# Will this change to a Trainium2 kernel pass its check?

The kernel runs 3 model parts in a row (tinystar, lstm, stablelm) on the 8 cores of one Trainium2 chip. It is written with Tile and Bass and kept as a source tree under src/, which a build step joins into one file. The check builds it, runs it in the instruction-level simulator with the race detector on, and compares the outputs with a reference. The source before the change passes.

## The change

~~~diff
--- a/src/schedule.py
+++ b/src/schedule.py
@@ -6,9 +6,9 @@
 from src.lstm import load as l_load, plan as l_plan, project as l_project, start as l_start, step as l_step
 from src.lstm.config import PAIR, PARTS, STEPS
 from src.stablelm import inputs as s_inputs, load as s_load, plan as s_plan, project as s_project, qkv as s_qkv, rope, score, soft, value
-from src.stablelm.config import CHUNKS, HELD, K as K_BLOCKS, LOADS, TURNS
+from src.stablelm.config import CHUNKS, HELD, K as K_BLOCKS, LOADS, SCORES, TURNS, VALUES
 from src.tinystar import attend, ffn, finish, load as t_load, plan as t_plan, project as t_project, qkv as t_qkv
-from src.tinystar.config import LAYERS, P, RUN
+from src.tinystar.config import DOWN_EARLY, DOWN_PARTS, LAYERS, P, RUN
 STAGES = ["setup"] + [f"t{i}.{s}" for i in range(LAYERS) for s in ("norm", "qkv", "attend", "proj", "ffn")]
 STAGES += ["hand"] + [f"l{s}" for s in range(STEPS)] + ["svalue", "sproj", "end"]
 def all_spans():
@@ -34,32 +34,30 @@
             k.stream.hold(every)
             for part in ("o", "up"):
                 t_load.weights(k, layer, part)
+            if layer == 1:
+                l_load.weights(k)
+            t_load.weights(k, layer, "down", range(0, DOWN_EARLY))
+            if layer == 0:
+                s_load.weights(k)
+            else:
+                ahead.loads("t1", None)
             qz, out = t_qkv.queries(k, layer, hT)
             warm.products(k, WARM_EXCHANGE, 6, out)
             keys, values = t_qkv.spread(k, every)
-            if layer == 0:
-                ahead.load(0)
-                ahead.load(1)
-            else:
-                l_load.weights(k)
             mixT = attend.attend(k, qz, keys, values)
-            t_load.weights(k, layer, "down")
+            t_load.weights(k, layer, "down", range(DOWN_EARLY, DOWN_PARTS))
             if layer == 0:
                 for part in ("kv", "q"):
                     t_load.weights(k, 1, part)
-                s_load.weights(k)
             out = t_project.attention_out(k, layer, mixT)
             warm.products(k, WARM_NORM, 4, out)
             hT = t_qkv.normed(k, layer, 1, 5)
             out = ffn.ffn(k, layer, hT)
             if layer + 1 < LAYERS:
                 warm.products(k, WARM_NORM, 4, out)
-            if layer == 0:
+            if layer == 1:
                 with k.tc.issue_after(k.mark.ins):
-                    ahead.turn(0)
-                    ahead.turn(1)
-            else:
-                ahead.load(2)
+                    ahead.turns("t1")
     return finish.rounded(k)
 def lstm(k, y0, y0T, between):
     slots = {n: flat(k.arena.tile(f"l_xT{n[1]}"), 2) for n in ("x1", "x2")}
@@ -74,14 +72,15 @@
         for s in range(STEPS):
             if s % PAIR == 0:
                 banks = l_step.input_parts(k, s)
-            between.loads(s, states[s] if s == 1 else None)
+            if s != HELD:
+                between.loads(s, states[s] if s == 1 else None)
             if s == 2:
                 l_project.step_rows(k, 1, states[2])
                 s_inputs.gather(k)
             l_step.state_part(k, s, banks, states[s])
             mine, twice = l_step.cell(k, s, banks, twice)
             states.append(l_step.spread(k, s, mine))
-            if s == 0:
+            if s == 3:
                 between.y0 = k.exchange.to_first("y0", y0[:])
             if s not in (0, 2):
                 l_project.step_rows(k, s - 1, states[s])
@@ -106,39 +105,43 @@
     def turn(self, chunk):
         s_load.turn(self.k, chunk, self.raw.pop(chunk))
     def loads(self, s, arrived):
-        if s == HELD and arrived is None:
-            return
-        if arrived is not None and s <= HELD:
+        if arrived is not None:
             self.k.stream.hold(arrived)
         for chunk in LOADS.get(s, ()):
             self.load(chunk)
+    def turns(self, s):
+        for chunk in TURNS.get(s, ()):
+            self.turn(chunk)
     def step(self, s):
         k = self.k
         if s == 2:
             self.hT = s_qkv.normed(k)
-        if s == 4:
+        if s == 3:
             ps = s_qkv.start(k)
             s_qkv.products(k, ps, self.hT, range(K_BLOCKS))
             self.qkv = s_qkv.rows(k, ps)
             rope.turn(k, self.qkv)
             self.qd = score.columns(k, self.qkv)
             score.new_key(k, self.qkv)
+        if s == 4:
+            self.ps = score.start(k)
+        if s in SCORES:
+            for c in range(*SCORES[s]):
+                score.past(k, self.ps, self.qd, c)
         if s == 5:
-            self.ps = score.start(k)
-            for c in range(CHUNKS - 1):
-                score.past(k, self.ps, self.qd, c)
-        if s == 6:
-            score.past(k, self.ps, self.qd, CHUNKS - 1)
             self.p = soft.softmax(k, score.stored(k, self.ps))
             self.new_ps = value.new_part(k, self.qkv)
             self.pd = value.columns(k, self.p)
-        for chunk in TURNS.get(s, ()):
-            self.turn(chunk)
+        if s == 6:
+            self.ps = value.start(k)
+        if s in VALUES:
+            for c in range(*VALUES[s]):
+                value.past(k, self.ps, self.pd, c)
+        self.turns(s)
 def stablelm(k, begun):
-    ps = value.start(k)
-    for c in range(CHUNKS):
-        value.past(k, ps, begun.pd, c)
-    return value.mix(k, ps, begun.new_ps)
+    for c in range(VALUES[STEPS - 1][1], CHUNKS):
+        value.past(k, begun.ps, begun.pd, c)
+    return value.mix(k, begun.ps, begun.new_ps)
 def run(tc, ctx, kit):
     k = kit
     k.arena = Arena(tc, ctx, all_spans(), STAGES)
--- a/src/stablelm/config.py
+++ b/src/stablelm/config.py
@@ -13,7 +13,9 @@
 CHUNKS = SEQS // CHUNK
 RAWS = 3
 TURN = 4
-LOADS = {0: (3,), 1: (4,), 2: (5, 6), 3: (7, 8), 5: (9, 10, 11, 12, 13), 6: (14, 15)}
-TURNS = {0: (2,), 1: (3,), 2: (4,), 4: (5, 6), 5: (7,)}
+LOADS = {"t1": (0, 1, 2), 0: (3,), 1: (4,), 2: (5, 6), 3: (7, 8), 4: (9, 10, 11, 12, 13), 6: (14, 15)}
+TURNS = {"t1": (0, 1, 2), 1: (3,), 2: (4,), 3: (5, 6), 4: (7,)}
 HELD = 2
+SCORES = {4: (0, 4), 5: (4, 8)}
+VALUES = {6: (0, 4), 7: (4, 7)}
 
--- a/src/stablelm/plan.py
+++ b/src/stablelm/plan.py
@@ -1,30 +1,30 @@
 from src.common import norm, params
 from src.common.arena import Span
 from src.common.kit import BF16, CORES, F32
-from src.stablelm.config import CHUNK, CHUNKS, HALF, HEAD, HI, K, LO, LOADS, OWN, OWN_WIDTH, P, PAST, RAWS, ROT, SEQS, TURNS
+from src.stablelm.config import CHUNK, CHUNKS, HALF, HEAD, HI, K, LO, LOADS, OWN, OWN_WIDTH, P, PAST, RAWS, ROT, SCORES, SEQS, TURNS
 PARAM_ROWS = 2 * K
 def spans():
     z = "end"
-    out = norm.spans("s", HALF, "l3", "l3") + params.spans("s", PARAM_ROWS, "hand", "hand", "l3")
+    out = norm.spans("s", HALF, "l2", "l2") + params.spans("s", PARAM_ROWS, "hand", "hand", "l2")
     out += [
-        Span("s_w_qkv", [P, K, 3 * OWN_WIDTH], BF16, "t0.ffn", "l4"),
+        Span("s_w_qkv", [P, K, 3 * OWN_WIDTH], BF16, "t0.attend", "l3"),
         Span("s_w_o", [P, K, OWN_WIDTH], BF16, "l7", z),
-        Span("s_b_qkv", [1, 3 * OWN_WIDTH], BF16, "hand", "l4"),
-        Span("s_turn", [P, 2 * ROT], BF16, "hand", "l4"),
+        Span("s_b_qkv", [1, 3 * OWN_WIDTH], BF16, "hand", "l3"),
+        Span("s_turn", [P, 2 * ROT], BF16, "hand", "l3"),
         Span("s_x", [P, CORES, P], BF16, "hand", z),
         Span("s_x_own", [P, OWN_WIDTH], BF16, "l2", z),
-        Span("s_hT", [P, K, P], BF16, "l3", "l4"),
-        Span("s_qkv", [P, 3 * OWN_WIDTH], F32, "l4", "l6"),
-        Span("s_rot", [P, 4, 2 * OWN, ROT], F32, "l4", "l4"),
-        Span("s_q", [P, OWN_WIDTH], BF16, "l4", "l4"),
-        Span("s_prod", [P, OWN_WIDTH], F32, "l4", "l4"),
-        Span("s_qd", [P, SEQS, 2, OWN], BF16, "hand", "l6"),
-        Span("s_new", [P, 8, OWN], F32, "l4", "l6"),
-        Span("s_sT", [P, SEQS * OWN], F32, "l6", "l6"),
-        Span("s_p", [P, LO, OWN, HI], BF16, "l6", "l6"),
-        Span("s_e", [P, OWN, LO, HI], F32, "l6", "l6"),
+        Span("s_hT", [P, K, P], BF16, "l2", "l3"),
+        Span("s_qkv", [P, 3 * OWN_WIDTH], F32, "l3", "l5"),
+        Span("s_rot", [P, 4, 2 * OWN, ROT], F32, "l3", "l3"),
+        Span("s_q", [P, OWN_WIDTH], BF16, "l3", "l3"),
+        Span("s_prod", [P, OWN_WIDTH], F32, "l3", "l3"),
+        Span("s_qd", [P, SEQS, 2, OWN], BF16, "hand", "l5"),
+        Span("s_new", [P, 8, OWN], F32, "l3", "l5"),
+        Span("s_sT", [P, SEQS * OWN], F32, "l5", "l5"),
+        Span("s_p", [P, LO, OWN, HI], BF16, "l5", "l5"),
+        Span("s_e", [P, OWN, LO, HI], F32, "l5", "l5"),
         Span("s_pd", [P, SEQS, LO, OWN], BF16, "hand", "svalue"),
-        Span("s_pv", [P, OWN_WIDTH], BF16, "l6", "l6"),
+        Span("s_pv", [P, OWN_WIDTH], BF16, "l5", "l5"),
         Span("s_mixT", [P, 2, P], BF16, "svalue", "svalue"),
         Span("s_mix_half", [P, 2, P], F32, "svalue", "svalue"),
         Span("s_odd", [HEAD, SEQS, OWN], F32, "svalue", "svalue"),
@@ -32,10 +32,11 @@
         Span("s_y2", [P, OWN_WIDTH], BF16, "sproj", z),
         Span("s_y2_all", [P, CORES, OWN_WIDTH], BF16, "l7", z),
     ]
-    turned = {0: "t0.ffn", 1: "t0.ffn"} | {c: f"l{s}" for s, chunks in TURNS.items() for c in chunks}
-    come = {c: f"l{s}" for s, chunks in LOADS.items() for c in chunks}
-    out += [Span(f"s_k{i}", [P, CHUNK, LO * HEAD], BF16, turned[i], "l5" if i < CHUNKS - 1 else "l6") for i in range(CHUNKS)]
-    out += [Span(f"s_raw{i}", [P, CHUNK, LO * HEAD], BF16, "t0.attend" if i < 2 else "t1.ffn", ("l4", "l5", "l4")[i]) for i in range(RAWS)]
+    stage = lambda s: s if isinstance(s, str) else f"l{s}"
+    turned = {c: {"t1": "t1.ffn"}.get(s, stage(s)) for s, chunks in TURNS.items() for c in chunks}
+    come = {c: {"t1": "t1.attend"}.get(s, stage(s)) for s, chunks in LOADS.items() for c in chunks}
+    out += [Span(f"s_k{i}", [P, CHUNK, LO * HEAD], BF16, turned[i], "l4" if i < SCORES[4][1] else "l5") for i in range(CHUNKS)]
+    out += [Span(f"s_raw{i}", [P, CHUNK, LO * HEAD], BF16, come[i], ("l3", "l4", "l3")[i]) for i in range(RAWS)]
     out += [Span(f"s_v{i}", [P, CHUNK, LO * HEAD], BF16, come[CHUNKS + i], "svalue") for i in range(CHUNKS)]
     return out
 
--- a/src/tinystar/config.py
+++ b/src/tinystar/config.py
@@ -8,5 +8,7 @@
 SCALE, EPS = 0.125, 1e-5
 MASKED = -1e30
 UP_COLS, DOWN_ROWS = 512, 4
+DOWN_PARTS = KH // DOWN_ROWS
+DOWN_EARLY = 2
 NORM_CHUNK = 384
 
--- a/src/tinystar/load.py
+++ b/src/tinystar/load.py
@@ -38,7 +38,7 @@
     k.nc.gpsimd.memset(k.arena.tile("t_qz")[:], 0.0)
     k.nc.gpsimd.memset(k.arena.tile("t_values")[:], 1.0)
     peak.constants(k)
-def weights(k, layer, part):
+def weights(k, layer, part, which=None):
     w = lambda name: k.ins[f"tinystar_w_{name}"][layer]
     by_k = lambda ap: ap.rearrange("(k p) n -> p k n", p=P)
     by_p = lambda ap: ap.rearrange("(p k) n -> p k n", p=P)
@@ -53,6 +53,6 @@
         for i in range(HIDDEN // UP_COLS):
             s.ring(f"up{layer}{i}", [P, KW, UP_COLS], (None, by_p(w("up"))[:, :, i * UP_COLS : (i + 1) * UP_COLS]))
     if part == "down":
-        for i in range(KH // DOWN_ROWS):
+        for i in which:
             s.ring(f"down{layer}{i}", [P, DOWN_ROWS, WIDTH], (None, by_k(w("down"))[:, i * DOWN_ROWS : (i + 1) * DOWN_ROWS, :]))
 
~~~

## Review

The diff moves several weight loads earlier in src/schedule.py, moves the loads of chunks 0 and 1 from layer 0 to layer 1, and calls ahead.loads("t1", None) and ahead.turns("t1"). Starting from its first hunk: in which order do the layers hold, load, attend and turn, and where is the object named between used?

~~~text
$ cat -n src/schedule.py | sed -n '14,93p'
14	def all_spans():
15	    return consts.spans("setup", "end") + warm.spans("setup", "l7") + stream.spans("setup", "t1.ffn") + t_plan.spans() + l_plan.spans() + s_plan.spans()
16	WARM_NORM, WARM_EXCHANGE = 12, 12
17	def flat(tile, lead):
18	    names = " ".join("abc"[: len(tile.shape) - lead])
19	    return tile[:].rearrange(f"p r {names} -> p r ({names})") if len(tile.shape) > 3 else tile[:]
20	def tinystar(k, ahead):
21	    x_in = t_load.tokens(k)
22	    t_load.norms(k)
23	    t_load.weights(k, 0, "kv")
24	    k.stream.hold(x_in[P - RUN :])
25	    t_load.weights(k, 0, "q")
26	    t_load.vectors(k)
27	    with k.exchange.session({f"kv{i}": k.arena.tile(f"t_kv_all{i}")[:] for i in range(LAYERS)}):
28	        for layer in range(LAYERS):
29	            hT = t_qkv.normed(k, layer, 0, 7, x_in if layer == 0 else None)
30	            every = t_qkv.keys_values(k, layer, hT)
31	            if layer == 0:
32	                t_load.mask(k)
33	                t_load.blanks(k)
34	            k.stream.hold(every)
35	            for part in ("o", "up"):
36	                t_load.weights(k, layer, part)
37	            qz, out = t_qkv.queries(k, layer, hT)
38	            warm.products(k, WARM_EXCHANGE, 6, out)
39	            keys, values = t_qkv.spread(k, every)
40	            if layer == 0:
41	                ahead.load(0)
42	                ahead.load(1)
43	            else:
44	                l_load.weights(k)
45	            mixT = attend.attend(k, qz, keys, values)
46	            t_load.weights(k, layer, "down")
47	            if layer == 0:
48	                for part in ("kv", "q"):
49	                    t_load.weights(k, 1, part)
50	                s_load.weights(k)
51	            out = t_project.attention_out(k, layer, mixT)
52	            warm.products(k, WARM_NORM, 4, out)
53	            hT = t_qkv.normed(k, layer, 1, 5)
54	            out = ffn.ffn(k, layer, hT)
55	            if layer + 1 < LAYERS:
56	                warm.products(k, WARM_NORM, 4, out)
57	            if layer == 0:
58	                with k.tc.issue_after(k.mark.ins):
59	                    ahead.turn(0)
60	                    ahead.turn(1)
61	            else:
62	                ahead.load(2)
63	    return finish.rounded(k)
64	def lstm(k, y0, y0T, between):
65	    slots = {n: flat(k.arena.tile(f"l_xT{n[1]}"), 2) for n in ("x1", "x2")}
66	    slots |= {f"state{s}": k.arena.tile(f"l_state{s}")[:] for s in range(1, STEPS + 1)}
67	    slots |= {"x3": k.arena.tile("s_x")[:], "y0": finish.buffer(k), "y10": l_project.buffer(k)}
68	    with k.exchange.session(slots), by_hand(k, "PE", "DVE", "ACT", "POOL"):
69	        l_start.inputs(k, y0T)
70	        twice = l_start.state(k)
71	        l_start.own_block(k)
72	        k.stream.hold(slots["x2"])
73	        states = [k.arena.tile("l_state0")[:]]
74	        for s in range(STEPS):
75	            if s % PAIR == 0:
76	                banks = l_step.input_parts(k, s)
77	            between.loads(s, states[s] if s == 1 else None)
78	            if s == 2:
79	                l_project.step_rows(k, 1, states[2])
80	                s_inputs.gather(k)
81	            l_step.state_part(k, s, banks, states[s])
82	            mine, twice = l_step.cell(k, s, banks, twice)
83	            states.append(l_step.spread(k, s, mine))
84	            if s == 0:
85	                between.y0 = k.exchange.to_first("y0", y0[:])
86	            if s not in (0, 2):
87	                l_project.step_rows(k, s - 1, states[s])
88	            between.step(s)
89	            if s < 2:
90	                warm.products(k, WARM_EXCHANGE, 7)
91	            if s == 2:
92	                between.loads(HELD, slots["x3"])
93	            if s == 5:
~~~

The printed lines show k.stream.hold(every) at line 34, then loads in program order, with layer 0 previously loading chunks 0 and 1 at 41-42. stream.spans at line 15 and k.stream.hold at 34 need their definitions. What else follows line 93, in particular the class the last hunk edits?

~~~text
$ cat -n src/schedule.py | sed -n '93,172p'
93	            if s == 5:
94	                finish.store(k, between.y0)
95	            if s == PARTS[0][1]:
96	                between.y1 = l_project.send(k, 0)
97	        l_project.step_rows(k, STEPS - 1, states[STEPS])
98	class Between:
99	    def __init__(self, k):
100	        self.k, self.raw = k, {}
101	    def load(self, chunk):
102	        if chunk < CHUNKS:
103	            self.raw[chunk] = s_load.keys(self.k, chunk)
104	        else:
105	            s_load.values(self.k, chunk - CHUNKS)
106	    def turn(self, chunk):
107	        s_load.turn(self.k, chunk, self.raw.pop(chunk))
108	    def loads(self, s, arrived):
109	        if s == HELD and arrived is None:
110	            return
111	        if arrived is not None and s <= HELD:
112	            self.k.stream.hold(arrived)
113	        for chunk in LOADS.get(s, ()):
114	            self.load(chunk)
115	    def step(self, s):
116	        k = self.k
117	        if s == 2:
118	            self.hT = s_qkv.normed(k)
119	        if s == 4:
120	            ps = s_qkv.start(k)
121	            s_qkv.products(k, ps, self.hT, range(K_BLOCKS))
122	            self.qkv = s_qkv.rows(k, ps)
123	            rope.turn(k, self.qkv)
124	            self.qd = score.columns(k, self.qkv)
125	            score.new_key(k, self.qkv)
126	        if s == 5:
127	            self.ps = score.start(k)
128	            for c in range(CHUNKS - 1):
129	                score.past(k, self.ps, self.qd, c)
130	        if s == 6:
131	            score.past(k, self.ps, self.qd, CHUNKS - 1)
132	            self.p = soft.softmax(k, score.stored(k, self.ps))
133	            self.new_ps = value.new_part(k, self.qkv)
134	            self.pd = value.columns(k, self.p)
135	        for chunk in TURNS.get(s, ()):
136	            self.turn(chunk)
137	def stablelm(k, begun):
138	    ps = value.start(k)
139	    for c in range(CHUNKS):
140	        value.past(k, ps, begun.pd, c)
141	    return value.mix(k, ps, begun.new_ps)
142	def run(tc, ctx, kit):
143	    k = kit
144	    k.arena = Arena(tc, ctx, all_spans(), STAGES)
145	    k.stream, k.exchange, k.params = Stream(k), Exchange(k), {}
146	    k.consts = consts.Consts(k)
147	    warm.clear(k)
148	    begun = Between(k)
149	    y0, y0T = tinystar(k, begun)
150	    s_load.vectors(k)
151	    score.clear(k)
152	    lstm(k, y0, y0T, begun)
153	    last = {"y11": k.arena.tile("l_y1_all")[:], "y2": k.arena.tile("s_y2_all")[:], "mixT": flat(k.arena.tile("s_mixT_all"), 2)}
154	    with k.exchange.session(last):
155	        s_load.out_weight(k)
156	        l_project.store(k, 0, begun.y1)
157	        mixT = stablelm(k, begun)
158	        y1 = l_project.send(k, 1)
159	        l_project.store(k, 1, y1)
160	        s_project.output(k, mixT)
~~~

Line 34 of src/schedule.py holds the stream on a gathered tile and line 15 calls stream.spans, and the diff reorders loads that are queued behind that hold. Where are hold, ring and Arena's tile defined, and which callers in src/ use the stream?

~~~text
$ grep -rnE 'def (hold|ring|tile|load|tokens|turn|spans|weights|past|start|new_part|columns)\b|stream\.|class (Arena|Stream|Span)|\bs\.(ring|take|load)' src
src/tinystar/peak.py:7:def spans(first, last):
src/tinystar/mix.py:22:def turn(k, pair, mixed, mixT):
src/tinystar/grid.py:7:def tokens(i):
src/tinystar/grid.py:17:def weights(p, i, c, h):
src/tinystar/project.py:19:    w = [k.stream.take(f"o{layer}{half}") for half in range(2)]
src/tinystar/plan.py:9:def spans():
src/tinystar/ffn.py:12:        w = k.stream.take(f"up{layer}{c}")
src/tinystar/ffn.py:21:        w = k.stream.take(f"down{layer}{c}")
src/tinystar/load.py:13:def tokens(k):
src/tinystar/load.py:41:def weights(k, layer, part):
src/tinystar/load.py:47:        s.ring(f"kv{layer}", [P, 2, KW, HEAD], (0, by_p(w("k"))), (1, by_p(w("v"))))
src/tinystar/load.py:51:            s.ring(f"{part}{layer}{half}", [P, KW // 2, WIDTH], (None, view[:, half * KW // 2 : (half + 1) * KW // 2, :]))
src/tinystar/load.py:54:            s.ring(f"up{layer}{i}", [P, KW, UP_COLS], (None, by_p(w("up"))[:, :, i * UP_COLS : (i + 1) * UP_COLS]))
src/tinystar/load.py:57:            s.ring(f"down{layer}{i}", [P, DOWN_ROWS, WIDTH], (None, by_k(w("down"))[:, i * DOWN_ROWS : (i + 1) * DOWN_ROWS, :]))
src/tinystar/qkv.py:14:    w = k.stream.take(f"kv{layer}")
src/tinystar/qkv.py:24:    w = [k.stream.take(f"q{layer}{half}") for half in range(2)]
src/schedule.py:15:    return consts.spans("setup", "end") + warm.spans("setup", "l7") + stream.spans("setup", "t1.ffn") + t_plan.spans() + l_plan.spans() + s_plan.spans()
src/schedule.py:24:    k.stream.hold(x_in[P - RUN :])
src/schedule.py:34:            k.stream.hold(every)
src/schedule.py:72:        k.stream.hold(slots["x2"])
src/schedule.py:101:    def load(self, chunk):
src/schedule.py:106:    def turn(self, chunk):
src/schedule.py:112:            self.k.stream.hold(arrived)
src/common/params.py:4:def spans(group, count, first, mid, last):
src/common/norm.py:4:def spans(prefix, width, first, last):
src/common/warm.py:4:def spans(first, last):
src/common/arena.py:13:class Span:
src/common/arena.py:42:class Arena:
src/common/arena.py:50:    def tile(self, name):
src/common/stream.py:6:def spans(first, last):
src/common/stream.py:10:class Stream:
src/common/stream.py:15:    def hold(self, arrived):
src/common/stream.py:17:    def load(self, tile, *parts):
src/common/stream.py:29:    def ring(self, name, shape, *parts):
src/common/consts.py:4:def spans(first, last):
src/common/exchange.py:36:        with self.k.tc.issue_after(self.k.stream.last):
src/lstm/plan.py:7:def spans():
src/lstm/load.py:4:def weights(k):
src/lstm/load.py:9:        s.load(tile, *[(tile[:, :, g, :], view[:, :, g, mine, :].rearrange("p k c n -> p k (c n)")) for g in range(GATES)])
src/lstm/load.py:11:    whole = lambda name, src: s.load(a.tile(name), (a.tile(name)[:], src))
(57 lines in all)
~~~

The class at 98 is Between, and loads takes chunks from LOADS. The search put hold, load and ring in src/common/stream.py at 15, 17 and 29. How does ring pick a buffer, and what does hold make later loads wait for?

~~~text
$ cat -n src/common/stream.py | sed -n '1,50p'
1	from src.common.arena import Span
2	from src.common.kit import BF16
3	from src.common.order import behind
4	SLOTS, SLOT_ELEMS = 10, 3072
5	DEPTH = 3
6	def spans(first, last):
7	    return [Span(f"ring{i}", [128, SLOT_ELEMS], BF16, first, last) for i in range(SLOTS)]
8	def corner(ap):
9	    return ap[(slice(0, 1),) * len(ap.shape)]
10	class Stream:
11	    def __init__(self, k):
12	        self.k, self.live, self.gate, self.last = k, {}, None, None
13	        self.slots = self.loads = 0
14	        self.sems = [k.tc.alloc_semaphore(f"stream{i}") for i in range(DEPTH)]
15	    def hold(self, arrived):
16	        self.gate = arrived
17	    def load(self, tile, *parts):
18	        k, sem = self.k, self.sems[self.loads % DEPTH]
19	        if self.gate is not None:
20	            k.nc.gpsimd.tensor_copy(out=corner(tile[:]), in_=corner(self.gate))
21	            self.gate = None
22	        with k.tc.tile_critical(name=f"load{self.loads}", done={(sem, 16 * len(parts)): [tile[:]]}) as section:
23	            for out, src in parts:
24	                k.nc.sync.dma_start(out=out, in_=src).then_inc(sem, 16)
25	        if self.last is not None:
26	            behind(k, section, self.last, "stream order")
27	        self.last = section
28	        self.loads += 1
29	    def ring(self, name, shape, *parts):
30	        tile = self.k.arena.fresh(f"ring{self.slots % SLOTS}", shape, BF16)
31	        self.slots += 1
32	        self.load(tile, *[(tile[:] if cut is None else tile[:, cut], src) for cut, src in parts])
33	        self.live[name] = tile
34	    def take(self, name):
35	        return self.live.pop(name)
~~~

stream.py 29-33 gives buffer number slots modulo 10 and line 26 orders each load behind the previous, so a claim made before an older reader matters; whether it overfills was not shown. The diff claims s_w_qkv and s_raw before t_qkv.queries, while spans name t0.attend and t1.attend. Starting from Arena at line 42: when may two spans share bytes, and when does tile make a tile on them?

~~~text
$ cat -n src/common/arena.py | sed -n '1,80p'
1	import random
2	import concourse.bass as bass
3	from concourse import mybir
4	SBUF_LIMIT = 192 * 1024
5	BANK_BYTES = 2048
6	ALIGN = 64
7	WIDTH = {mybir.dt.float32: 4, mybir.dt.int32: 4, mybir.dt.uint32: 4, mybir.dt.bfloat16: 2}
8	def per_partition(shape, dtype):
9	    n = WIDTH[dtype]
10	    for d in shape[1:]:
11	        n *= d
12	    return n
13	class Span:
14	    def __init__(self, name, shape, dtype, first, last, at=None):
15	        self.name, self.shape, self.dtype = name, list(shape), dtype
16	        self.first, self.last, self.at = first, last, at
17	        self.bytes = -(-per_partition(shape, dtype) // ALIGN) * ALIGN
18	def lay(order, live):
19	    done, found = [], {}
20	    for s in order:
21	        a, b = live[s.name]
22	        at = s.at or 0
23	        for lo, hi in sorted((found[o.name], found[o.name] + o.bytes) for o in done if live[o.name][0] <= b and a <= live[o.name][1]):
24	            if at + s.bytes <= lo:
25	                break
26	            assert s.at is None or hi <= at, f"{s.name} is pinned on used bytes"
27	            at = max(at, hi)
28	        found[s.name] = at
29	        done.append(s)
30	    return found, max(found[s.name] + s.bytes for s in order)
31	def place(spans, stages):
32	    index = {s: i for i, s in enumerate(stages)}
33	    live = {s.name: (index[s.first], index[s.last]) for s in spans}
34	    shake, best = random.Random(1), None
35	    for n in range(400):
36	        weight = {s.name: s.bytes * shake.uniform(1 - n / 400, 1) for s in spans}
37	        found, top = lay(sorted(spans, key=lambda s: (s.at is None, -weight[s.name], live[s.name][0])), live)
38	        best = min(best or (top, found), (top, found), key=lambda x: x[0])
39	        if best[0] <= SBUF_LIMIT:
40	            return best[1]
41	    raise AssertionError(f"the plan takes {best[0]} bytes of a partition, {SBUF_LIMIT} are there")
42	class Arena:
43	    def __init__(self, tc, ctx, spans, stages):
44	        assert len({s.name for s in spans}) == len(spans), "two spans share a name"
45	        self.spans = {s.name: s for s in spans}
46	        self.offsets = place(spans, stages)
47	        self.sbuf = ctx.enter_context(tc.tile_pool(name="arena", bufs=1))
48	        self.psum = ctx.enter_context(tc.tile_pool(name="banks", bufs=1, space=bass.MemoryType.PSUM))
49	        self.made, self.count = {}, 0
50	    def tile(self, name):
51	        if name not in self.made:
52	            s = self.spans[name]
53	            self.made[name] = self.sbuf.tile(s.shape, s.dtype, name=name, tag=name, offset=self.offsets[name])
54	        return self.made[name]
55	    def fresh(self, name, shape=None, dtype=None):
56	        s = self.spans[name]
57	        self.count += 1
58	        shape, dtype = shape or s.shape, dtype or s.dtype
59	        assert per_partition(shape, dtype) <= s.bytes, f"{name}: {shape} does not fit"
60	        label = f"{name}_{self.count}"
61	        return self.sbuf.tile(list(shape), dtype, name=label, tag=label, offset=self.offsets[name])
62	    def bank(self, number, shape, dtype=mybir.dt.float32):
63	        self.count += 1
64	        n = per_partition(shape, dtype)
65	        assert number * BANK_BYTES + n <= 8 * BANK_BYTES
66	        label = f"bank{number}_{self.count}"
67	        return self.psum.tile(list(shape), dtype, name=label, tag=label, offset=number * BANK_BYTES)
~~~

arena.py 23-29 lets two spans share bytes when their stages do not overlap, and tile at 50-54 makes the pool's tile at the first call for a name, at a fixed offset. Hazard: s_w_qkv, s_raw or the lstm weights claimed before queries may lie on a tile that queries or spread still use and whose span ends at qkv. Which spans does src/tinystar/plan.py, listed by the last search, end at t0.qkv or t1.qkv?

~~~text
$ cat -n src/tinystar/plan.py | sed -n '1,60p'
1	from src.common import norm, params
2	from src.common.arena import Span
3	from src.common.kit import BF16, CORES, F32
4	from src.tinystar import grid, peak
5	from src.tinystar.config import BLOCKS, CHUNKS, KH, KW, LAYERS, P, RUN, WIDTH
6	from src.tinystar.mix import SUMMED
7	FIRST, LAST, END = "t0.norm", "t1.ffn", "hand"
8	PARAM_ROWS = LAYERS * KW + LAYERS * KH + LAYERS
9	def spans():
10	    a, z = "setup", LAST
11	    out = norm.spans("t", WIDTH, FIRST, z) + params.spans("t", PARAM_ROWS, a, "t0.norm", z)
12	    out += [
13	        Span("t_x_in", [P, WIDTH], BF16, a, "t0.norm"),
14	        Span("t_x", [P, WIDTH], F32, a, END),
15	        Span("t_core", [P, 1], F32, a, a),
16	        Span("t_order", [P, CHUNKS, RUN], F32, a, a),
17	        Span("t_mask", [P, CHUNKS, RUN], BF16, a, z),
18	        Span("t_norms_in", [P, 4, LAYERS, KW], BF16, a, "t0.norm"),
19	        Span("t_norms", [P, 4, LAYERS, KW], F32, a, z),
20	        Span("t_bias", [1, 2 * LAYERS * WIDTH], BF16, a, z),
21	        Span("t_hT", [P, KW, P], BF16, FIRST, z),
22	        Span("t_qz", [P, KW, 2, P], BF16, a, z),
23	        Span("t_kv", [P, P], BF16, FIRST, z),
24	        Span("t_keys", [P, BLOCKS, CHUNKS, P], BF16, FIRST, z),
25	        Span("t_vT", [P, BLOCKS, CHUNKS, P], BF16, FIRST, z),
26	        Span("t_values", [P, BLOCKS, CHUNKS, SUMMED], BF16, a, z),
27	        Span("t_mixT", [P, KW, P], BF16, FIRST, z),
28	        Span("t_hidT", [P, KH, P], BF16, FIRST, z),
29	        Span("t_y0", [P, WIDTH], BF16, END, "l7"),
30	        Span("t_y0T", [P, BLOCKS, KW, RUN], BF16, END, END),
31	    ]
32	    out += [Span(f"t_kv_all{i}", [P, CORES, P], BF16, a, f"t{i}.attend") for i in range(LAYERS)]
33	    for i in range(2):
34	        out += [Span(f"t_p{i}", [P, grid.TOTAL], BF16, FIRST, z), Span(f"t_recip{i}", [P, 2], F32, FIRST, z), Span(f"t_mix{i}", [P, P], BF16, FIRST, z)]
35	    out += peak.spans(FIRST, z)
36	    return out
~~~

src/tinystar/plan.py 13-32 ends t_x_in, t_norms_in and t_core before qkv, t_kv_all at its layer's attend, so s_raw and s_w_qkv starting at attend miss it. Open from the diff: PSUM banks, since score.start moves to step 4 and value.start to step 6; ring counts; k.mark. Which bank numbers are taken where, and what are the constants?

~~~text
$ grep -rnE '\.bank\(|k\.mark|mark = |^(HIDDEN|KH|KW|WIDTH|KH,|UP_COLS|PAIR|PARTS|STEPS|BANK|BANKS|[A-Z_, ]*(HIDDEN|KH|BANK|STEPS)[A-Z_, ]*) ?=|Span\("l_w|Span\(f"l_w' src
src/tinystar/mix.py:9:    bank = a.bank(6 + pair % 2, [P, 512])
src/tinystar/config.py:2:TOKENS, WIDTH, HEADS, HEAD, HIDDEN, LAYERS = 1024, 768, 12, 64, 3072, 2
src/tinystar/config.py:3:KW, KH = WIDTH // P, HIDDEN // P
src/tinystar/project.py:20:    ps = k.arena.bank(0, [P, WIDTH])
src/tinystar/finish.py:8:    ps = a.bank(5, [P, WIDTH], BF16)
src/tinystar/ffn.py:9:    rows = a.bank(6, [P, WIDTH])
src/tinystar/ffn.py:13:        ps = a.bank(c % 4, [P, per, P])
src/tinystar/attend.py:8:        ps = k.arena.bank(3 * (pair % 2) + b, [128, cols])
src/tinystar/qkv.py:7:    ps = a.bank(bank, [P, WIDTH], BF16)
src/tinystar/qkv.py:15:    ps = a.bank(2, [P, P])
src/tinystar/qkv.py:25:    ps = a.bank(0, [P, KW, P])
src/tinystar/qkv.py:44:    ps = a.bank(3, [P, BLOCKS, CHUNKS, HEAD], BF16)
src/schedule.py:58:                with k.tc.issue_after(k.mark.ins):
src/common/params.py:21:        ps = a.bank(bank, [P, total], BF16)
src/common/norm.py:28:        k.mark = nc.vector.tensor_scalar(out=out[:, i, :], in0=ps[:, s * P : (s + 1) * P], scalar1=gain[:, i : i + 1], scalar2=bias[:, i : i + 1], op0=ALU.mult, op1=ALU.add)
src/common/warm.py:9:    zeros, ps = k.arena.tile("zeros"), k.arena.bank(bank, [P, COLS])
src/common/arena.py:5:BANK_BYTES = 2048
src/common/arena.py:7:WIDTH = {mybir.dt.float32: 4, mybir.dt.int32: 4, mybir.dt.uint32: 4, mybir.dt.bfloat16: 2}
src/lstm/step.py:7:        ps = a.bank(b, [P, len(gates), PAIR * SEQS])
src/lstm/config.py:2:STEPS, SEQS, WIDTH, GATES = 8, 96, 1024, 4
src/lstm/config.py:6:PARTS = ((0, 6), (6, 8))
src/lstm/config.py:10:BANKS = ((G, I), (F,), (O,))
src/lstm/config.py:11:PAIR = 2
src/lstm/start.py:25:    ps = a.bank(7, [P, K + 2, SEQS], BF16)
src/lstm/project.py:5:    ps = a.bank(3, [SEQS, P])
src/lstm/plan.py:9:        Span("l_w_in", [P, K, GATES, P], BF16, LOAD, LAST),
src/lstm/plan.py:10:        Span("l_w_back", [P, K, GATES, P], BF16, LOAD, LAST),
src/lstm/plan.py:11:        Span("l_w_o", [P, K, P], BF16, LOAD, LAST),
src/stablelm/soft.py:6:    ps, new, e, p = a.bank(4, [P, OWN, PAST]), a.tile("s_new"), a.tile("s_e"), a.tile("s_p")
src/stablelm/config.py:4:K, KHALF = WIDTH // P, HALF // P
src/stablelm/config.py:9:PAIR = HEAD // 2
src/stablelm/score.py:15:    ps = a.bank(6, [P, 2, SEQS], BF16)
src/stablelm/score.py:24:    return k.arena.bank(7, [P, SEQS, OWN])
src/stablelm/project.py:5:    ps, w = a.bank(4, [P, OWN_WIDTH]), a.tile("s_w_o")
src/stablelm/value.py:6:    ps, pd = a.bank(7, [P, LO, SEQS], BF16), a.tile("s_pd")
src/stablelm/value.py:19:    ps = a.bank(6, [P, 2, SEQS], BF16)
src/stablelm/value.py:24:    return k.arena.bank(4, [P, SEQS, 2, OWN])
src/stablelm/qkv.py:8:    ps = a.bank(6, [P, HALF], BF16)
src/stablelm/qkv.py:14:    ps, bias = k.arena.bank(4, [P, 3 * OWN_WIDTH]), k.arena.tile("s_b_qkv")
~~~

Banks: lstm/project takes 3, stablelm's qkv 6 and 4, score 6 and 7, soft 4, value 7, 6 and 4, finish 5; HIDDEN is 3072, so ring makes 1+2+2+6 buffers before down, and down's first two are numbers 11 and 12, positions 1 and 2, where q0 lies. The search pointed to src/common/exchange.py:36. What do gathers and to_first wait on with stream.last, now that down, lstm and chunk loads precede spread?

~~~text
$ cat -n src/common/exchange.py | sed -n '1,78p'
1	from contextlib import contextmanager
2	from concourse.bass import MemoryType
3	from concourse.libnrt import CoreAddress, get_dma_mask_from_physical
4	from concourse.replica_groups import logical_to_physical_core_id
5	from src.common.kit import CORES
6	from src.common.order import ENGINES
7	ARMS = 128
8	GROUPS = [list(range(CORES))]
9	class Exchange:
10	    def __init__(self, k):
11	        self.k, self.cc, self.slots = k, None, {}
12	    @contextmanager
13	    def session(self, slots):
14	        with self.k.tc.collective(replica_groups=GROUPS, shared_outs=list(slots.values()), sems=len(slots)) as cc:
15	            self.cc, self.slots = cc, {n: (ap, sem) for (n, ap), sem in zip(slots.items(), cc.sems)}
16	            yield
17	        self.cc, self.slots = None, {}
18	    def gather(self, name, mine, pattern="R p f -> S p R f"):
19	        out, sem = self.slots[name]
20	        inc = self.cc.remote_dma_broadcast_einops(out, mine, remote_sem=sem, repeat=pattern)
21	        self.cc.wait_inc(sem, inc, acquire=[out])
22	        return out
23	    def to_first(self, name, mine):
24	        out, sem = self.slots[name]
25	        self.k.nc.scalar.dma_start(out=slot(out, 0), in_=mine)
26	        arrived = sum(bin(route(r, r)[1]).count("1") for r in range(1, CORES))
27	        for arm in self.k.tc.SwitchCoreId([ENGINES["POOL"]], n=ARMS):
28	            rank = arm.logical % CORES
29	            if rank:
30	                first, mask = route(arm.logical, rank)
31	                self.cc.remote_dma(slot(out, rank), mine, remote_sem=sem, pid=first.pnc, routing_id=first.rid, dma_engine_mask=mask)
32	            else:
33	                self.cc.wait_inc(sem, arrived, acquire=[out])
34	        return out
35	    def on_first(self, store):
36	        with self.k.tc.issue_after(self.k.stream.last):
37	            for arm in self.k.tc.SwitchCoreId([ENGINES["SP"]], n=ARMS):
38	                if arm.logical % CORES == 0:
39	                    store()
40	def slot(buffer, rank):
41	    return buffer[:, rank] if buffer.space == MemoryType.SB else buffer[rank]
42	def route(logical, rank):
43	    here, there = logical_to_physical_core_id(logical, 0), logical_to_physical_core_id(logical - rank, 0)
44	    return CoreAddress.from_physical(there), get_dma_mask_from_physical(here, there)
~~~

Exchange lines 20-21 gather without stream.last, and on_first at 36 alone uses it, for the stores; to_first at 27-33 announces the arrivals on core 0 by cc.wait_inc with acquire=[out], and is now called after the spread of step 3. So spread waits on no early load there. From schedule 103 and 107: on which engines does turn copy, and which raw buffer does keys pick?

~~~text
$ cat -n src/stablelm/load.py | sed -n '1,60p'
1	from src.common.kit import U32
2	from src.common.params import Params
3	from src.stablelm.config import CHUNK, K, LO, OWN_WIDTH, P, RAWS, ROT, TURN
4	def vectors(k):
5	    rows = lambda name: k.ins[f"stablelm_{name}"].rearrange("(n p) -> n p", p=P)
6	    k.params["s"] = Params(k, "s", [(n, K, [(rows(n), 0, 0)]) for n in ("g_a", "b_a")], bank=6)
7	    bias, turn = k.arena.tile("s_b_qkv"), k.arena.tile("s_turn")
8	    for i, name in enumerate("qkv"):
9	        k.nc.sync.dma_start(out=bias[:, i * OWN_WIDTH : (i + 1) * OWN_WIDTH], in_=k.ins[f"stablelm_b_{name}"].unsqueeze(0))
10	    for i, name in enumerate(("cos", "sin")):
11	        k.nc.sync.dma_start(out=turn[:, i * ROT : (i + 1) * ROT], in_=k.ins[f"stablelm_{name}"].to_broadcast([P, ROT]))
12	def weights(k):
13	    tile = k.arena.tile("s_w_qkv")
14	    src = lambda name: k.ins[f"stablelm_w_{name}"].rearrange("(k p) n -> p k n", p=P)
15	    k.stream.load(tile, *[(tile[:, :, i * OWN_WIDTH : (i + 1) * OWN_WIDTH], src(name)) for i, name in enumerate("qkv")])
16	def out_weight(k):
17	    tile = k.arena.tile("s_w_o")
18	    k.stream.load(tile, (tile[:], k.ins["stablelm_w_o"].rearrange("(k p) n -> p k n", p=P)))
19	def cache(k, name, chunk):
20	    view = k.ins[f"stablelm_{name}_past"].rearrange("b h (s l) e -> (h s) b (l e)", l=LO)
21	    return view[:, chunk * CHUNK : (chunk + 1) * CHUNK, :]
22	def keys(k, chunk):
23	    raw = k.arena.fresh(f"s_raw{chunk % RAWS}")
24	    k.stream.load(raw, (raw[:], cache(k, "k", chunk)))
25	    return raw
26	def turn(k, chunk, raw):
27	    out = k.arena.tile(f"s_k{chunk}")
28	    for b in range(0, CHUNK, TURN):
29	        flat = lambda t: t[:, b : b + TURN, :].rearrange("p b f -> p (b f)").bitcast(U32)
30	        k.nc.vector.transpose(out=flat(out), in_=flat(raw))
31	def values(k, chunk):
32	    tile = k.arena.tile(f"s_v{chunk}")
33	    k.stream.load(tile, (tile[:], cache(k, "v", chunk)))
~~~

load.py 28-30 turns on DVE, and keys at 23 takes s_raw by chunk modulo 3. Open: whether t1.ffn, now also holding s_k2, fits SBUF, and whether the lstm spans that end by l3 are done before loads(4) claims five values. Where do lstm spans begin and end?

~~~text
$ grep -rnE '^(P|K|LO|LO, HI|SEQS.*|CHUNK|CHUNKS|BLOCKS.*|RUN|OWN.*|HALF.*|PAST.*|TOTAL|SUMMED|LOAD.*|LAST.*|FIRST.*|TOKENS.*|HEAD.*|WIDTH.*|HEADS.*|ROT.*) ?=|^[A-Z, _]*\b(SEQS|LOAD|LO|RUN|OWN)\b[A-Z, _]*=|Span\(f?"(l_|zeros|\{|warm|ident|pk|t_peak|t_m)|self.offsets = place' src
src/tinystar/peak.py:8:    out = [Span("t_minus", [P, P], BF16, "setup", last)]
src/tinystar/mix.py:4:SUMMED = HEAD + 1
src/tinystar/config.py:1:P = 128
src/tinystar/config.py:2:TOKENS, WIDTH, HEADS, HEAD, HIDDEN, LAYERS = 1024, 768, 12, 64, 3072, 2
src/tinystar/config.py:4:BLOCKS, RUN = 4, 32
src/tinystar/config.py:7:CHUNKS = 2
src/tinystar/grid.py:4:TOTAL = sum(COLS)
src/tinystar/grid.py:6:BLOCKS_OF = ((0,), (1, 3), (2,))
src/tinystar/plan.py:7:FIRST, LAST, END = "t0.norm", "t1.ffn", "hand"
src/tinystar/plan.py:17:        Span("t_mask", [P, CHUNKS, RUN], BF16, a, z),
src/tinystar/plan.py:27:        Span("t_mixT", [P, KW, P], BF16, FIRST, z),
src/tinystar/plan.py:34:        out += [Span(f"t_p{i}", [P, grid.TOTAL], BF16, FIRST, z), Span(f"t_recip{i}", [P, 2], F32, FIRST, z), Span(f"t_mix{i}", [P, P], BF16, FIRST, z)]
src/common/params.py:3:P = 128
src/common/params.py:6:        Span(f"{group}_rows", [count, P], BF16, first, mid),
src/common/params.py:7:        Span(f"{group}_cols", [P, count], F32, first, last),
src/common/transpose.py:1:P = 128
src/common/norm.py:6:        Span(f"{prefix}_stats", [P, 8, STATS], F32, first, last),
src/common/norm.py:7:        Span(f"{prefix}_moments", [P, 4], F32, first, last),
src/common/norm.py:8:        Span(f"{prefix}_unit", [P, width], BF16, first, last),
src/common/warm.py:5:    return [Span("zeros", [P, COLS], BF16, first, last)]
src/common/arena.py:7:WIDTH = {mybir.dt.float32: 4, mybir.dt.int32: 4, mybir.dt.uint32: 4, mybir.dt.bfloat16: 2}
src/common/arena.py:46:        self.offsets = place(spans, stages)
src/common/consts.py:3:P = 128
src/common/consts.py:6:        Span("ident_f32", [P, P], F32, first, last),
src/common/consts.py:7:        Span("ident", [P, P], BF16, first, last),
src/lstm/config.py:1:P = 128
src/lstm/config.py:2:STEPS, SEQS, WIDTH, GATES = 8, 96, 1024, 4
src/lstm/config.py:3:K = WIDTH // P
src/lstm/plan.py:6:LOAD, HAND, LAST = "t1.attend", "hand", "l7"
src/lstm/plan.py:9:        Span("l_w_in", [P, K, GATES, P], BF16, LOAD, LAST),
src/lstm/plan.py:10:        Span("l_w_back", [P, K, GATES, P], BF16, LOAD, LAST),
src/lstm/plan.py:11:        Span("l_w_o", [P, K, P], BF16, LOAD, LAST),
src/lstm/plan.py:12:        Span("l_b_in", [GATES, P], BF16, LOAD, HAND),
src/lstm/plan.py:13:        Span("l_bias", [P, GATES], F32, HAND, LAST),
src/lstm/plan.py:14:        Span("l_b_o", [1, P], BF16, LOAD, LAST),
src/lstm/plan.py:15:        Span("l_h0", [SEQS, WIDTH], BF16, LOAD, HAND),
src/lstm/plan.py:16:        Span("l_c0", [SEQS, P], BF16, LOAD, HAND),
src/lstm/plan.py:17:        Span("l_xT1", [P, CORES, SOURCE_K, RUN], BF16, HAND, LAST),
src/lstm/plan.py:18:        Span("l_xT2", [P, CORES, 2, SOURCE_K, RUN], BF16, HAND, LAST),
src/lstm/plan.py:19:        Span("l_x_own", [P, ROWS], BF16, HAND, LAST),
(58 lines in all)
~~~

Lstm weights start at t1.attend (plan.py 6-16) and the printed ones end at hand or l7; chunk sizes and later state spans were not printed, so the SBUF total stays open. The main risk left is q0 overwritten by early down: ring 11 and 12 take positions 1 and 2, which src/tinystar/qkv.py:24 takes later. What does queries read and wait for there?

~~~text
$ cat -n src/tinystar/qkv.py | sed -n '1,60p'
1	from src.common import norm, transpose
2	from src.common.kit import ALU, BF16, F32
3	from src.tinystar.config import BLOCKS, CHUNKS, EPS, HEAD, KW, NORM_CHUNK, P, RUN, WIDTH
4	def normed(k, layer, which, bank, x=None):
5	    a = k.arena
6	    unit = norm.centre(k, "t", (x or a.tile("t_x"))[:], WIDTH, EPS, NORM_CHUNK)
7	    ps = a.bank(bank, [P, WIDTH], BF16)
8	    transpose.spread_blocks(k, ps, unit, KW)
9	    hT, cols = a.fresh("t_hT"), a.tile("t_norms")
10	    norm.gain_bias(k, hT, ps, cols[:, 2 * which, layer], cols[:, 2 * which + 1, layer], KW)
11	    return hT
12	def keys_values(k, layer, hT):
13	    nc, a = k.nc, k.arena
14	    w = k.stream.take(f"kv{layer}")
15	    ps = a.bank(2, [P, P])
16	    for i in range(KW):
17	        for n in range(2):
18	            nc.tensor.matmul(ps[n * HEAD : (n + 1) * HEAD, :], lhsT=w[:, n, i, :], rhs=hT[:, i, :], start=i == 0, stop=i == KW - 1)
19	    mine = a.fresh("t_kv")
20	    nc.vector.tensor_scalar(out=mine[:], in0=ps[:], scalar1=k.params["t"].col("b_kv", layer, 1), scalar2=None, op0=ALU.add)
21	    return k.exchange.gather(f"kv{layer}", mine[:])
22	def queries(k, layer, hT):
23	    nc, a = k.nc, k.arena
24	    w = [k.stream.take(f"q{layer}{half}") for half in range(2)]
25	    ps = a.bank(0, [P, KW, P])
26	    for n in range(KW):
27	        for i in range(KW):
28	            out = nc.tensor.matmul(ps[:, n, :], lhsT=w[i // 3][:, i % 3, n * P : (n + 1) * P], rhs=hT[:, i, :], start=i == 0, stop=i == KW - 1)
29	    qz, bias = a.tile("t_qz"), k.params["t"].col("b_q", layer * KW, KW)
30	    for h in range(2):
31	        rows = slice(h * HEAD, (h + 1) * HEAD)
32	        for lo, hi in ((0, 4), (4, KW)):
33	            spread = bias[rows, lo:hi].unsqueeze(2).to_broadcast([HEAD, hi - lo, P])
34	            nc.vector.tensor_tensor(out=qz[rows, lo:hi, h, :], in0=ps[rows, lo:hi, :], in1=spread, op=ALU.add)
35	    return qz, out
36	def spread(k, every):
37	    nc, a = k.nc, k.arena
38	    keys, vT, values = a.fresh("t_keys"), a.fresh("t_vT"), a.tile("t_values")
39	    order = lambda t: t.rearrange("p i c (r j) -> p i (c r) j", j=RUN)
40	    src = every.rearrange("p r (i j) -> p i r j", j=RUN)
41	    nc.vector.tensor_copy(order(keys[0:HEAD]), src[0:HEAD])
42	    nc.scalar.copy(out=order(keys[HEAD:P]), in_=src[0:HEAD])
43	    nc.gpsimd.tensor_copy(order(vT[HEAD:P]), src[HEAD:P])
44	    ps = a.bank(3, [P, BLOCKS, CHUNKS, HEAD], BF16)
45	    for i in range(BLOCKS):
46	        for c in range(CHUNKS):
47	            nc.tensor.transpose(ps[:, i, c, :], vT[HEAD:P, i, c, :], k.consts.ident[HEAD:P, HEAD:P])
48	    nc.vector.tensor_copy(values[:, :, :, 0:HEAD], ps[:])
49	    return keys, values
~~~

Queries' matmuls at 28 read q0 and hT; no stream load behind q is needed there, so down waiting on q0 closes no cycle on these lines, while Tile's own release rule stays unread. Now the SBUF total at t1.ffn, with s_k2 added: what are the chunk and qkv weight sizes in src/stablelm/config.py, which the diff edits?

~~~text
$ cat -n src/stablelm/config.py | sed -n '1,22p'
1	P = 128
2	SEQS, WIDTH, HEADS, HEAD, PAST = 128, 2048, 32, 64, 128
3	HALF = WIDTH // 2
4	K, KHALF = WIDTH // P, HALF // P
5	OWN = HEADS // 8
6	OWN_WIDTH = OWN * HEAD
7	LO = 4
8	HI = PAST // LO
9	PAIR = HEAD // 2
10	ROT = 8
11	SCALE, EPS = 0.125, 1e-6
12	CHUNK = 16
13	CHUNKS = SEQS // CHUNK
14	RAWS = 3
15	TURN = 4
16	LOADS = {0: (3,), 1: (4,), 2: (5, 6), 3: (7, 8), 5: (9, 10, 11, 12, 13), 6: (14, 15)}
17	TURNS = {0: (2,), 1: (3,), 2: (4,), 4: (5, 6), 5: (7,)}
18	HELD = 2
~~~

Config lines 1-13 give 16*4*64*2 = 8192 bytes a chunk and 16*768*2 = 24576 for s_w_qkv. At t1.ffn that is ring 10*6144 = 61440, s_w_qkv 24576 and six chunks 49152, together 135168 of 196608; the remaining spans were only partly printed, so the fit stays likely, not closed. Does the changed kernel pass?

## Verdict

1. The change queues down's first two parts, s_w_qkv, lstm weights and chunks 0-2 before queries, shifts StableLM a step earlier and moves y0 to step 3.
2. Ring: kv0 is 0, q0 1-2, o0 3-4, up0 5-10, so early down takes 11 and 12, positions 1 and 2, before qkv.py:24 takes q0; in layer 1, 28 and 29 share q1's positions 8 and 9. Before, queries came first. Queries' matmuls (26-28) need q and hT, no later load, so no cycle shows. Tile's release rule was not read: open, though the old down claimed o0's positions 3-4 before attention_out took them.
3. Spread waits on no stream.last (exchange.py 18-22); in exchange.py on_first alone uses it.
4. Arena: t_kv_all ends at its layer's attend, s_w_qkv and s_raw begin at attend, so live tiles do not share.
5. Raws: 0/3/6, 1/4/7, 2/5; each turn (DVE, load.py 26-30) precedes its reload.
6. Banks: score 7 runs over steps 4-5, softmax 4 at 5, value.start takes 128*2*4*4 = 4096 bytes, banks 4-5, from 6. lstm/step's numbers were not read: open, likely clear.
7. s_k2 adds 8192 bytes at t1.ffn; the complete sum is open, likely fitting.
8. Weightiest is the early claim on q; likely it only delays down. The kernel likely passes.

Forecast: passes.

## The check

~~~text
tile_stack_tinystar_lstm_stablelm.py: 39 modules, 1245 lines
Relative error of output 0 in the simulator: 4.514e-03
Relative error of output 1 in the simulator: 4.790e-03
Relative error of output 2 in the simulator: 5.901e-03
1 passed
~~~

## What the pass rests on

The verdict's answer was right: the check passed, with relative errors under 6e-3. The diff's SCORES gives step 4 chunks 0-3, then turns(4) turns chunk 7 at the end of that step, so the count keeps score.past off an unwritten s_k7. Which tile does past read, and on which engine?

~~~text
$ grep -rnE 's_k|def past|def start|def stored|matmul|SCORES|score\.|self\.turns' src/stablelm/score.py
23:def start(k):
25:def past(k, ps, qd, chunk):
26:    keys = k.arena.tile(f"s_k{chunk}")[:].rearrange("p b (l two) -> p b two l", two=2)
30:            k.nc.tensor.matmul(ps[:, s, :], lhsT=keys[:, b, par, :], rhs=qd[:, s, par, :], start=par == 0, stop=par == 1)
31:def stored(k, ps):
~~~

Beside the tile that past reads, the way in which an unwritten tile fails needs the library's rule. Where under lib/concourse is a read of a tile with no earlier writer refused or reported, and with which words?

~~~text
$ grep -rnE 'uninitialized|before (it is|being|any) writ|never (been )?written|no writer|unwritten|potentially conflicting' lib/concourse
(library or docs, not printed)
~~~

score.py 26-30 takes tile s_k of the chunk and reads it as lhsT of nc.tensor.matmul on PE; bass_interp_rust.pyi 461-463 says of the interpreter's last-writer tracker that, with check_uninitialized_reads at its default True, a read that finds unwritten bytes or those of another tensor raises. Does widening the step-4 count past chunk 3 up to chunk 7 make the kernel fail that way?

The count SCORES[4] = (0, 4) keeps score.past at step 4 away from chunk 7. In Between.step the scores of a step precede self.turns(s), and TURNS[4] = (7,) turns s_k7 on DVE only afterwards. With (0, 8) the PE matmuls for chunk 7 come in program order before any write of s_k7. The matmuls should read bytes of s_k7 that are unwritten or still another tensor's: a bad read.

~~~diff
--- a/src/stablelm/config.py
+++ b/src/stablelm/config.py
@@ -16,6 +16,6 @@
 LOADS = {"t1": (0, 1, 2), 0: (3,), 1: (4,), 2: (5, 6), 3: (7, 8), 4: (9, 10, 11, 12, 13), 6: (14, 15)}
 TURNS = {"t1": (0, 1, 2), 1: (3,), 2: (4,), 3: (5, 6), 4: (7,)}
 HELD = 2
-SCORES = {4: (0, 4), 5: (4, 8)}
+SCORES = {4: (0, 8), 5: (8, 8)}
 VALUES = {6: (0, 4), 7: (4, 7)}
 
~~~

Bad read: the build likely succeeds, then the simulator stops at a PE matmul of score.py line 30 that reads s_k7, named as uninitialized or as potentially conflicting with an earlier tensor.

~~~text
tile_stack_tinystar_lstm_stablelm.py: 39 modules, 1245 lines
E   concourse.bass_interp.WorkerFailure: Worker process crashed during simulation: 1 (exit code 1), 2 (exit code 1), 3 (exit code 1), 4 (exit code 1), 5 (exit code 1), 6 (exit code 1), 7 (exit code 1), 8 (exit code 1)
E   Worker 1 raised RuntimeError: Attempt to read data for sbuf tensor s_k7_3042 (id: 229) accessed memory that's potentially conflicting with
E     - s_w_qkv_276 (debug: Some(OpDebugInfo(OpDebugInfoData { op_name: None, tensorizer_id: None, filename: Some("tile_stack_tinystar_lstm_stablelm.py"), lineno: Some(72), bass_funcname: Some("common_arena__Arena.tile"), kernel_name: Some("test_tile_stack_tinystar_lstm_stablelm:timed_kernel"), 
E    [len(self.mem_ids) = 252]
E   caused by RuntimeError: in instruction I-6586: OpDebugInfo(OpDebugInfoData { op_name: None, tensorizer_id: None, filename: Some("tile_stack_tinystar_lstm_stablelm.py"), lineno: Some(654), bass_funcname: Some("stablelm_score__past"), kernel_name: Some("test_tile_stack_tinystar_lstm_stablelm:timed_kernel"), 
E   (The other workers' errors are in this exception's `raised`, and on stderr.)
1 failed
~~~

## Why

In src/schedule.py, Between.step issues the scores of a step before self.turns(s). The change turns chunk 7 at step 4 and scores chunks 0-3 at step 4 and 4-7 at step 5, so score.past reads s_k7 after its turn has been issued. With SCORES[4] widened to (0, 8), the reads of chunk 7 were issued before that turn, and the run stopped in score.past: the bytes of s_k7 potentially conflicted with s_w_qkv. That patch also ended the spans of s_k4 to s_k7 at l4 instead of l5. The runs do not isolate the early down loads, the banks, the SBUF fit or the move of y0. Where score.past for chunk 7 came after that chunk's turn in program order, the kernel passed; where it came before, the read of s_k7 failed.

Read before the verdict: src/schedule.py:14-93, src/schedule.py:93-172, src/common/stream.py:1-50, src/common/arena.py:1-80, src/tinystar/plan.py:1-60, src/common/exchange.py:1-78, src/stablelm/load.py:1-60, src/tinystar/qkv.py:1-60, src/stablelm/config.py:1-22.
